# Will this change to a Trainium2 kernel pass its check?

The kernel runs 3 model parts in a row (jina, sd15, granite350) on the 8 cores of one Trainium2 chip. It is written with Tile and Bass and kept as a source tree under src/, which a build step joins into one file. The check builds it, runs it in the instruction-level simulator with the race detector on, and compares the outputs with a reference. The source before the change passes.

## The change

~~~diff
--- a/src/common/arena.py
+++ b/src/common/arena.py
@@ -21,7 +21,6 @@
     "granite_rows": (176, 13),
     "granite_rotation": (206, 1.75),
     "granite_keys": (190, 16),
-    "sd15_memory": (190, 6),
 }
 class Region:
     def __init__(self, arena, start, size):
--- a/src/common/stream.py
+++ b/src/common/stream.py
@@ -1,3 +1,7 @@
+def blocks(tensor, dst, src, width=256):
+    n = dst.shape[-1]
+    cut = lambda ap, a: ap[:, a : min(n, a + width)] if len(ap.shape) == 2 else ap[:, :, a : min(n, a + width)]
+    return [(tensor, cut(dst, a), cut(src, a)) for a in range(0, n, width)]
 class Stream:
     def __init__(self, k):
         self.k = k
--- a/src/granite/load.py
+++ b/src/granite/load.py
@@ -1,3 +1,4 @@
+from src.common.stream import blocks
 from src.granite.config import PAIRS
 TILED = "(t p) c -> p t c"
 STEP = PAIRS // 4
@@ -13,5 +14,5 @@
 def weights(k, names, after):
     t = k.granite
     tensors = {"q": t.wq, "k": t.wk, "v": t.wv, "o": t.wo, "gate": t.w_gate, "up": t.w_up, "down": t.w_down}
-    k.stream.load("g_load_w", [_weight(k, tensors[x], x) for x in names], after=after)
+    k.stream.load("g_load_w", [load for x in names for load in blocks(*_weight(k, tensors[x], x))], after=after)
 
--- a/src/jina/attend.py
+++ b/src/jina/attend.py
@@ -50,20 +50,15 @@
         s.dve(k.dve.tensor_scalar(out=diag[:], in0=k.const.eye[:], scalar1=t.inv[b][:], scalar2=None, op0=ALU.mult))
 def turn(k, u):
     t, b, b4, b5, pt, diag = k.jina, u.b, k.ps.b4, k.ps.b5, k.jina.pt[u.d], k.jina.diag[u.d]
-    with Section(k, "j_turn", pt, b4) as s:
+    with Section(k, "j_turn", pt) as s:
         at = lambda j: slice(128 * j, 128 * j + 128)
-        for j in range(4):
-            last = mm.turn(k, b4[:, at(j)], t.p[b][:, at(j)], diag[:])
-        n = s.pe(last)
-        k.act.wait_ge(s.PE, n)
-        s.act(k.act.copy(out=pt[:, 0:512], in_=b4[:]))
-        for j in range(2):
-            last = mm.turn(k, b5[:, at(j)], t.p[b][:, at(4 + j)], diag[:])
-        s.out(s.PE, s.pe(last), t.p[b], diag, b5)
-def leave(k, u):
-    pt, b5 = k.jina.pt[u.d], k.ps.b5
-    with Section(k, "j_leave", pt, b5) as s:
-        s.dve(k.dve.tensor_copy(out=pt[:, 512:768], in_=b5[:, 0:256]))
+        for bank, first, count in ((b4, 0, 4), (b5, 4, 2)):
+            for j in range(count):
+                last = mm.turn(k, bank[:, at(j)], t.p[b][:, at(first + j)], diag[:])
+            n = s.pe(last)
+            k.act.wait_ge(s.PE, n)
+            s.out(s.ACT, s.act(k.act.copy(out=pt[:, 128 * first : 128 * (first + count)], in_=bank[:, 0 : 128 * count])), bank)
+        s.out(s.PE, n, t.p[b], diag)
 def mix(k, u):
     t, p, pt, half = k.jina, u.p, k.jina.pt[u.d], u.p.part.half
     bank = k.ps.b6 if u.c == 2 else k.ps.b7
@@ -77,11 +72,7 @@
         blocks = 128 // half
         dst = p.mix[:, blocks * u.i : blocks * (u.i + 1), :]
         split = lambda ap: ap.rearrange("p (s i) -> p s i", i=half)
-        if u.c == 1:
-            k.act.wait_ge(s.PE, n)
-            s.act(k.act.activation(out=dst[:, :, 0:half], in_=split(bank[:, 0:128]), func=ACT.Identity, bias=vectors.column(k, "jina_b_v", 0, 128)))
-        else:
-            k.dve.wait_ge(s.PE, n)
-            bias = vectors.column(k, "jina_b_v", 1, 64)
-            s.dve(k.dve.tensor_scalar(out=dst[0:64, :, half : 2 * half], in0=split(out), scalar1=bias, scalar2=None, op0=ALU.add))
+        k.act.wait_ge(s.PE, n)
+        part, src, rows = (dst[:, :, 0:half], bank[:, 0:128], 128) if u.c == 1 else (dst[0:64, :, half : 2 * half], out, 64)
+        s.act(k.act.activation(out=part, in_=split(src), func=ACT.Identity, bias=vectors.column(k, "jina_b_v", u.c - 1, rows)))
 
--- a/src/jina/load.py
+++ b/src/jina/load.py
@@ -1,4 +1,5 @@
 from concourse import bass
+from src.common.stream import blocks
 TILED = "(t p) c -> p t c"
 def _weight(k, w, x):
     return w, w[:], k.ins[f"jina_w_{x}"][:, :].rearrange(TILED, p=128)
@@ -22,7 +23,8 @@
             loads.append((t.xo, t.xo[at : at + p.half, :], rows[bass.ds(k.pid, 1), parity][0]))
             at += p.half
     wo = ins["jina_w_o"][:, :].rearrange("(g r) f -> r g f", r=192)
-    loads += [(t.wo_ab, t.wo_ab[:], wo[0:128]), (t.wo_c, t.wo_c[0:64], wo[128:192])]
-    loads += [_weight(k, w, x) for w, x in ((t.w_gate, "gate"), (t.w_up, "up"), (t.w_down, "down"))]
+    loads += blocks(t.wo_ab, t.wo_ab[:], wo[0:128]) + blocks(t.wo_c, t.wo_c[0:64], wo[128:192])
+    for w, x in ((t.w_gate, "gate"), (t.w_up, "up"), (t.w_down, "down")):
+        loads += blocks(*_weight(k, w, x))
     k.stream.load("j_load_own", loads)
 
--- a/src/jina/qkv.py
+++ b/src/jina/qkv.py
@@ -24,9 +24,13 @@
         for f in range(6):
             last = mm.turn(k, bank[:, 128 * f : 128 * f + 128], t.x[i][:, 128 * f : 128 * f + 128], k.const.eye[:])
         n = s.pe(last)
-        k.dve.wait_ge(s.PE, n)
-        src = bank[:, 0:768].rearrange("p (f r) -> p f r", f=6)
-        free.append((s.DVE, s.dve(k.dve.tensor_copy(out=t.x_t[:, :, 128 * i : 128 * i + 128], in_=src))))
+        dst, src = t.x_t[:, :, 128 * i : 128 * i + 128], bank[:, 0:768].rearrange("p (f r) -> p f r", f=6)
+        if i % 2:
+            k.act.wait_ge(s.PE, n)
+            free.append((s.ACT, s.act(k.act.copy(out=dst, in_=src))))
+        else:
+            k.dve.wait_ge(s.PE, n)
+            free.append((s.DVE, s.dve(k.dve.tensor_copy(out=dst, in_=src))))
 def _features(k, ps, w, lo, hi, n):
     t = k.jina
     for a in range(0, n, 512):
--- a/src/schedule.py
+++ b/src/schedule.py
@@ -88,8 +88,6 @@
             j_attend.scores(k, u[n + 1], pair[(n + 1) % 2])
         if n < 9:
             j_attend.weigh(k, u[n], pair[n % 2])
-        if n >= 2:
-            j_attend.leave(k, u[n - 2])
         if 1 <= n < 10:
             j_attend.invert(k, u[n - 1])
             j_attend.turn(k, u[n - 1])
@@ -109,8 +107,8 @@
     exchange.scatter(k, rest.mix_in[:], rest.mix[:], "side")
     ffn.table(k, ffn.TANH)
     j_mixer.add_bias(k, crit)
-    s_memory.make(k)
-    warm(k, ps.P0, 5)
+    _keys(k, 6, (ps.P0, 0), (ps.b4, 0), (ps.b5, 0))
+    warm(k, ps.P0, 3)
     there = token.new(k)
     banks = (ps.b7[:], 0), (ps.P1[:, 0:512], 0), (ps.P1[:, 512:1024], 1)
     ffn.whole(k, j_mixer.net(k, crit), (ps.P1, ps.b6, ps.b7), banks, there)
@@ -118,9 +116,8 @@
     g_load.past_keys(k, 1, None)
     ffn.table(k, ffn.LOGS)
     exchange.scatter(k, crit.sums[:], crit.all[:])
+    s_memory.make(k)
     exchange.gather(k, k.sd15.cross[:], k.sd15.pack[:], "side")
-    j_mixer.project(k, rest)
-    norm.center(k, j_mixer.job(k, rest, "a"))
     vectors.make(k, 1, ps.b4)
     j_mixer.total(k, crit)
     g_load.weights(k, "q", token.drop(k))
@@ -132,14 +129,13 @@
     drip = lambda n: lambda: _drip(k, n)
     _norm(k, s_own.first_job(k, crit.y_t), lambda: warm(k, ps.P1, 3, 512), lambda: None)
     exchange.gather(k, every, t.h[:].rearrange(FLAT))
-    norm.finish(k, j_mixer.job(k, rest, "a"))
+    j_mixer.project(k, rest)
+    norm.layer(k, j_mixer.job(k, rest, "a"))
     exchange.gather(k, rest.all[:], rest.x1_b[:].rearrange(FLAT), "side")
     s_own.residual(k, crit.y_t)
-    rows_out.turn(k, crit.y_t, crit.y, 6, 32, ps.P0)
-    turn(3)()
     s_own.scores(k)
     g_load.weights(k, "kv", token.drop(k))
-    turn(3)()
+    turn(4)()
     s_own.values(k)
     exchange.scatter(k, sums, every)
     k.drip = ffn.drip(k, j_mixer.net(k, rest))
@@ -148,7 +144,7 @@
     ffn.table(k, ffn.LOGS)
     s_cross.total(k)
     g_load.weights(k, "o", token.drop(k))
-    _norm(k, s_cross.job(k, "c"), drip(3), lambda: None)
+    norm.layer(k, s_cross.job(k, "c"))
     s_cross.add_bias(k, "sd15_b_co")
     s_cross.scores(k)
     ffn.table(k, ffn.TANH)
@@ -157,18 +153,19 @@
     ffn.table(k, ffn.LOGS)
     s_cross.project(k)
     g_keys.rotation(k)
-    _norm(k, s_cross.job(k, "m"), drip(3), lambda: None)
+    norm.layer(k, s_cross.job(k, "m"))
+    rows_out.turn(k, crit.y_t, crit.y, 6, 32, ps.P0)
     exchange.gather(k, every, t.h[:].rearrange(FLAT))
     rows_out.send(k, "j_crit", crit.y, 32, 768, k.outs[0][0:256, :])
     ffn.table(k, ffn.TANH)
     s_cross.add_bias(k, "sd15_b_down")
     j_mixer.add_bias(k, rest)
-    drip(9)()
+    drip(12)()
     there = token.new(k)
     ffn.whole(k, s_feed.net(k), (ps.P1, ps.b6, ps.b7), ((ps.b7[:], 0), (ps.P1[:, 0:512], 0), (ps.P1[:, 512:1024], 1)), there)
     g_load.past_values(k, 0, 3, there)
     exchange.scatter(k, sums, every)
-    drip(9)()
+    drip(12)()
     ffn.table(k, ffn.LOGS)
     s_feed.total(k)
     g_load.past_values(k, 3, 4, token.drop(k))
@@ -177,16 +174,16 @@
     t, ps, rest, crit = k.granite, k.ps, k.jina.rest, k.jina.crit
     every, sums = t.all[:, :, 0:128], t.sums[:, :, 0:128]
     g_project.start(k, k.sd15.y_t)
-    _keys(k, 4, (ps.P0, 0), (ps.b7, 0))
+    _keys(k, 2, (ps.P0, 0), (ps.b7, 0))
     norm.rms(k, g_project.job(k, "a"))
     _keys(k, 2, (ps.P0, 0), (ps.b7, 0))
     g_project.project(k)
-    _keys(k, 4, (ps.P0, 0), (ps.b7, 0))
-    _drip(k, 4)
+    _keys(k, 2, (ps.P0, 0), (ps.b7, 0))
+    _drip(k, 3)
     g_attend.scores(k)
-    _drip(k, 5)
+    _drip(k, 6)
     g_attend.weights(k)
-    _drip(k, 60)
+    _drip(k, 9)
     exchange.scatter(k, rest.sums[:], rest.all[:], "side")
     g_attend.values(k)
     rows_out.turn(k, k.sd15.y_t, k.sd15.y, 5, 32, ps.P0)
--- a/src/sd15/load.py
+++ b/src/sd15/load.py
@@ -1,3 +1,4 @@
+from src.common.stream import blocks
 TILED = "(t p) c -> p t c"
 def memory(k):
     t, ins = k.sd15, k.ins
@@ -12,11 +13,11 @@
 def cross(k, after):
     t, (_, _, cq) = k.sd15, _weight(k, k.sd15.wcq, "cq")
     co = k.ins["sd15_w_co"][:, :].rearrange("(h e) c -> e h c", h=8)
-    k.stream.load("s_load_cross", [(t.wcq, t.wcq[:, :, 0:640], cq), (t.wco, t.wco[:], co)], after=after)
+    k.stream.load("s_load_cross", blocks(t.wcq, t.wcq[:, :, 0:640], cq) + blocks(t.wco, t.wco[:], co), after=after)
 def feed(k, after):
     t, down = k.sd15, k.ins["sd15_w_down"]
-    k.stream.load("s_load_feed", [
-        _weight(k, t.w_gate, "gate"), _weight(k, t.w_up, "up"),
-        (t.w_down, t.w_down[:, 0:2, :], down[0:256, :].rearrange(TILED, p=128)), (t.w_down, t.w_down[0:64, 2, :], down[256:320, :]),
-    ], after=after)
+    loads = [*blocks(*_weight(k, t.w_gate, "gate")), *blocks(*_weight(k, t.w_up, "up"))]
+    loads += blocks(t.w_down, t.w_down[:, 0:2, :], down[0:256, :].rearrange(TILED, p=128))
+    loads += blocks(t.w_down, t.w_down[0:64, 2, :], down[256:320, :])
+    k.stream.load("s_load_feed", loads, after=after)
 
--- a/src/sd15/plan.py
+++ b/src/sd15/plan.py
@@ -10,7 +10,7 @@
     t.wo = w.place("s_wo", [WIDTH, D])
     t.w_gate, t.w_up = (w.place(f"s_w_{x}", [128, TILES, 320]) for x in ("gate", "up"))
     t.w_down = w.place("s_w_down", [128, 3, D])
-    m = arena.region("sd15_memory")
+    m = arena.region("jina_rows", jina.rest.scratch)
     t.mem, t.mem_t = m.place("s_mem", [128, 768]), m.place("s_mem_t", [128, 6, 128])
     t.wck, t.wcv = (m.place(f"s_wc{x}", [128, 6, WIDTH]) for x in "kv")
     t.pack = m.place("s_pack", [128, MEM + WIDTH])
~~~

## Review

The change moves the sd15 memory tiles into region jina_rows at jina.rest.scratch and reorders the schedule. What regions, sizes and placement rules does arena.py define?

~~~text
$ cat -n src/common/arena.py | sed -n '1,80p'
1	from types import SimpleNamespace
2	from concourse import mybir
3	F32, BF16 = mybir.dt.float32, mybir.dt.bfloat16
4	SIZE = 212768
5	BANK = 512
6	KB = 1024
7	MAP = {
8	    "const": (0, 6),
9	    "jina_weights": (6, 27),
10	    "granite_feed": (6, 12),
11	    "tokens": (33, 0.25),
12	    "jina_rows": (33.25, 59.75),
13	    "jina_attn": (93, 66),
14	    "sd15_rows": (93, 6.25),
15	    "granite_past": (99.25, 16),
16	    "granite_wq": (119, 16),
17	    "granite_wo": (135, 16),
18	    "granite_wkv": (151, 8),
19	    "sd15_weights": (159, 31),
20	    "granite_values": (159, 16),
21	    "granite_rows": (176, 13),
22	    "granite_rotation": (206, 1.75),
23	    "granite_keys": (190, 16),
24	    "sd15_memory": (190, 6),
25	}
26	class Region:
27	    def __init__(self, arena, start, size):
28	        self.arena, self.start, self.size, self.used = arena, start, size, 0
29	    def place(self, name, shape, dtype=BF16):
30	        nbytes = 4 if dtype == F32 else 2
31	        for n in shape[1:]:
32	            nbytes *= n
33	        at = self.used
34	        self.used = -(-(at + nbytes) // 32) * 32
35	        assert self.used <= self.size, f"{name}: {self.used} bytes, the region has {self.size}"
36	        return self.arena.nc.alloc_sbuf_tensor_at(name, list(shape), dtype, offset=self.arena.base + self.start + at)
37	class Arena:
38	    def __init__(self, nc):
39	        self.nc = nc
40	        self.base = -(-nc.sbuf_base // 32) * 32
41	        nc.alloc_sbuf_tensor("arena", [128, SIZE], mybir.dt.uint8)
42	        self.ps = SimpleNamespace()
43	        for i in range(2):
44	            setattr(self.ps, f"P{i}", nc.alloc_psum_tensor(f"P{i}", [128, 2 * BANK], F32))
45	        for i in range(4, 8):
46	            setattr(self.ps, f"b{i}", nc.alloc_psum_tensor(f"b{i}", [128, BANK], F32))
47	        self.consts, self.tokens = self.region("const"), self.region("tokens")
48	    def region(self, name, skip=0):
49	        start, size = (int(n * KB) for n in MAP[name])
50	        assert start + size <= SIZE, name
51	        return Region(self, start + skip, size - skip)
~~~

A region is a start plus a skip, and its assert checks one region's own size; sd15_memory lay at 190 KB with granite_keys at the same start, and jina_rows runs from 33.25 KB for 59.75 KB. Which lines of src/ open a region, place a tile or set a scratch offset?

~~~text
$ grep -rnE '\.region\(|\.place\(|scratch|\.skip' src
src/schedule.py:27:    k.const = consts.place(k.arena)
src/schedule.py:28:    k.jina = j_plan.place(k.arena)
src/schedule.py:29:    k.sd15 = s_plan.place(k.arena, k.jina)
src/schedule.py:30:    k.granite = g_plan.place(k.arena, k.jina)
src/common/arena.py:47:        self.consts, self.tokens = self.region("const"), self.region("tokens")
src/common/consts.py:10:    c.eye, c.ones = r.place("eye", [128, 128]), r.place("ones", [128, 128])
src/common/consts.py:11:    c.ramp = r.place("ramp", [128, 128], F32)
src/common/consts.py:12:    c.sign = r.place("sign", [128, 1], F32)
src/common/consts.py:13:    c.sign_row, c.own_row = r.place("sign_row", [1, 1], F32), r.place("own_row", [1, 4])
src/common/consts.py:14:    c.eps = {e: r.place(f"eps{e}", [128, 1], F32) for e in (1e-05, 1e-06)}
src/common/consts.py:15:    c.raw = [r.place(f"vec_raw{i}", [128, 128]) for i in range(2)]
src/common/consts.py:16:    c.vec = [r.place(f"vec{i}", [128, 128], F32) for i in range(2)]
src/common/token.py:5:    return r.place(f"token{r.used}", [1, 1], F32)
src/jina/plan.py:6:    _attention(t, arena.region("jina_attn"))
src/jina/plan.py:7:    w = arena.region("jina_weights")
src/jina/plan.py:8:    t.wo_ab, t.wo_c = (w.place(f"j_wo_{x}", [128, 4, D]) for x in ("ab", "c"))
src/jina/plan.py:9:    t.w_gate, t.w_up = (w.place(f"j_w_{x}", [128, TILES, HIDDEN]) for x in ("gate", "up"))
src/jina/plan.py:10:    t.w_down = w.place("j_w_down", [128, HIDDEN // 128, D])
src/jina/plan.py:11:    r = arena.region("jina_rows")
src/jina/plan.py:15:    t.xo = r.place("j_xo", [96, D])
src/jina/plan.py:16:    t.xo_t = r.place("j_xo_t", [128, TILES, 96], F32)
src/jina/plan.py:17:    t.y_s = r.place("s_y", [32, 640])
src/jina/plan.py:20:    t.x = [r.place(f"j_x{i}", [128, D]) for i in range(6)]
src/jina/plan.py:21:    t.x_t = r.place("j_x_t", [128, TILES, D])
src/jina/plan.py:22:    t.wq, t.wk, t.wv = (r.place(f"j_w{x}", [128, TILES, 192]) for x in "qkv")
src/jina/plan.py:24:    t.gap = r.place("j_gap", [128, 2, 640], F32)
src/jina/plan.py:26:    third = r.place("j_s2", [128, D], F32), r.place("j_p2", [128, D])
src/jina/plan.py:28:    t.slope = r.place("j_slope", [128, 3], F32)
src/jina/plan.py:29:    t.bias = [r.place(f"j_bias{c}", [128, 2, 640], F32) for c in range(3)]
src/jina/plan.py:30:    t.k_ab, t.k_c = r.place("j_k_ab", [128, D]), r.place("j_k_c", [64, D])
src/jina/plan.py:31:    t.q_ab, t.q_c = r.place("j_q_ab", [128, 384]), r.place("j_q_c", [64, 384])
src/jina/plan.py:32:    t.v = r.place("j_v", [128, 6, 192])
src/jina/plan.py:33:    t.s = [*(r.place(f"j_s{i}", [128, D], F32) for i in range(2)), third[0]]
src/jina/plan.py:34:    t.p = [*(r.place(f"j_p{i}", [128, D]) for i in range(2)), third[1]]
src/jina/plan.py:35:    t.pt = [r.place(f"j_pt{i}", [128, D]) for i in range(2)]
src/jina/plan.py:36:    t.diag = [r.place(f"j_diag{i}", [128, 128]) for i in range(2)]
src/jina/plan.py:37:    t.low, t.sum, t.inv = ([r.place(f"j_{x}{i}", [128, 1], F32) for i in range(3)] for x in ("low", "sum", "inv"))
src/jina/plan.py:40:    p.mix = r.place(f"j_mix_{n}", [128, 8, rows])
src/jina/plan.py:41:    p.mix_in = r.place(f"j_mix_in_{n}", [128, 8, rows])
src/jina/plan.py:42:    p.x1 = r.place(f"j_x1_{n}", [128, TILES, rows], F32)
(100 lines in all)
~~~

The list, cut at 40 lines, names the place calls of the constants and the plans at src/schedule.py lines 27 to 30 and shows src/jina/plan.py opening jina_rows at line 11, but it did not show where scratch is set. Where is jina.rest.scratch set, and which jina tiles lie from there on?

~~~text
$ cat -n src/jina/plan.py | sed -n '1,70p'
1	from types import SimpleNamespace
2	from src.common.arena import F32
3	from src.jina.config import CRIT, D, HIDDEN, REST, TILES
4	def place(arena):
5	    t = SimpleNamespace(crit=SimpleNamespace(part=CRIT), rest=SimpleNamespace(part=REST))
6	    _attention(t, arena.region("jina_attn"))
7	    w = arena.region("jina_weights")
8	    t.wo_ab, t.wo_c = (w.place(f"j_wo_{x}", [128, 4, D]) for x in ("ab", "c"))
9	    t.w_gate, t.w_up = (w.place(f"j_w_{x}", [128, TILES, HIDDEN]) for x in ("gate", "up"))
10	    t.w_down = w.place("j_w_down", [128, HIDDEN // 128, D])
11	    r = arena.region("jina_rows")
12	    for p in (t.crit, t.rest):
13	        _rows(p, r)
14	        _feed(p, r)
15	    t.xo = r.place("j_xo", [96, D])
16	    t.xo_t = r.place("j_xo_t", [128, TILES, 96], F32)
17	    t.y_s = r.place("s_y", [32, 640])
18	    return t
19	def _attention(t, r):
20	    t.x = [r.place(f"j_x{i}", [128, D]) for i in range(6)]
21	    t.x_t = r.place("j_x_t", [128, TILES, D])
22	    t.wq, t.wk, t.wv = (r.place(f"j_w{x}", [128, TILES, 192]) for x in "qkv")
23	    at = r.used
24	    t.gap = r.place("j_gap", [128, 2, 640], F32)
25	    after, r.used = r.used, at
26	    third = r.place("j_s2", [128, D], F32), r.place("j_p2", [128, D])
27	    r.used = after
28	    t.slope = r.place("j_slope", [128, 3], F32)
29	    t.bias = [r.place(f"j_bias{c}", [128, 2, 640], F32) for c in range(3)]
30	    t.k_ab, t.k_c = r.place("j_k_ab", [128, D]), r.place("j_k_c", [64, D])
31	    t.q_ab, t.q_c = r.place("j_q_ab", [128, 384]), r.place("j_q_c", [64, 384])
32	    t.v = r.place("j_v", [128, 6, 192])
33	    t.s = [*(r.place(f"j_s{i}", [128, D], F32) for i in range(2)), third[0]]
34	    t.p = [*(r.place(f"j_p{i}", [128, D]) for i in range(2)), third[1]]
35	    t.pt = [r.place(f"j_pt{i}", [128, D]) for i in range(2)]
36	    t.diag = [r.place(f"j_diag{i}", [128, 128]) for i in range(2)]
37	    t.low, t.sum, t.inv = ([r.place(f"j_{x}{i}", [128, 1], F32) for i in range(3)] for x in ("low", "sum", "inv"))
38	def _rows(p, r):
39	    n, rows = p.part.name, p.part.rows
40	    p.mix = r.place(f"j_mix_{n}", [128, 8, rows])
41	    p.mix_in = r.place(f"j_mix_in_{n}", [128, 8, rows])
42	    p.x1 = r.place(f"j_x1_{n}", [128, TILES, rows], F32)
43	    p.x1_b = r.place(f"j_x1_b_{n}", [128, TILES, rows])
44	    p.all = r.place(f"j_all_{n}", [128, 8, TILES * rows])
45	    p.sums = r.place(f"j_sums_{n}", [128, 8, TILES * rows])
46	    p.y_t = r.place(f"j_y_t_{n}", [128, TILES, rows])
47	    p.y = r.place(f"j_y_{n}", [rows, D])
48	    p.z, p.c, p.w = (r.place(f"j_{x}_{n}", [128, TILES, rows], F32) for x in "zcw")
49	    p.z_b, p.q = (r.place(f"j_{x}_{n}", [128, TILES, rows]) for x in ("z_b", "q"))
50	    p.r = r.place(f"j_r_{n}", [128, 2, rows], F32)
51	def _feed(p, r):
52	    n, rows = p.part.name, p.part.count
53	    p.scratch = r.used
54	    p.big = [[r.place(f"j_f{i}{j}_{n}", [128, rows], F32) for i in range(3)] for j in range(2 if rows == 256 else 1)]
55	    p.hid = [r.place(f"j_hid{m}_{n}", [128, rows]) for m in range(3)]
~~~

The rest scratch holds j_f and j_hid tiles of the rest feed, and the change now lays s_mem, s_mem_t, s_wck, s_wcv and s_pack at the rest scratch. The order of issue is changed at many lines of src/schedule.py, whose lines 28 to 30 place the plans. In what order does the unchanged schedule run the jina and sd15 phases?

~~~text
$ cat -n src/schedule.py | sed -n '1,80p'
1	from src.common import consts, exchange, ffn, norm, rows_out, token, vectors
2	from src.common.ctx import Ctx
3	from src.common.warm import warm
4	from src.granite import attend as g_attend
5	from src.granite import config as granite
6	from src.granite import feed as g_feed
7	from src.granite import keys as g_keys
8	from src.granite import load as g_load
9	from src.granite import plan as g_plan
10	from src.granite import project as g_project
11	from src.jina import attend as j_attend
12	from src.jina import config as jina
13	from src.jina import load as j_load
14	from src.jina import mixer as j_mixer
15	from src.jina import plan as j_plan
16	from src.jina import qkv as j_qkv
17	from src.sd15 import config as sd15
18	from src.sd15 import cross as s_cross
19	from src.sd15 import feed as s_feed
20	from src.sd15 import load as s_load
21	from src.sd15 import memory as s_memory
22	from src.sd15 import own as s_own
23	from src.sd15 import plan as s_plan
24	FLAT = "p m r -> p (m r)"
25	def run(tc, ins, outs):
26	    k = Ctx(tc, ins, outs)
27	    k.const = consts.place(k.arena)
28	    k.jina = j_plan.place(k.arena)
29	    k.sd15 = s_plan.place(k.arena, k.jina)
30	    k.granite = g_plan.place(k.arena, k.jina)
31	    k.vec_rows = vectors.table(jina.VECTORS, sd15.VECTORS + granite.VECTORS)
32	    with tc.manual_schedule():
33	        _begin(k)
34	        _jina(k)
35	        _sd15(k)
36	        _granite(k)
37	def _norm(k, job, gap, rest):
38	    norm.center(k, job)
39	    gap()
40	    norm.finish(k, job)
41	    rest()
42	def _begin(k):
43	    name = lambda layer: [n for n, _ in layer]
44	    t, ps = k.jina, k.ps
45	    j_load.keys(k)
46	    consts.make(k)
47	    k.dve.memset(k.sd15.wcq[:, :, 640:688], 0.0)
48	    k.dve.memset(t.wo_c[64:128], 0.0)
49	    for p in (t.crit, t.rest):
50	        k.dve.memset(p.mix[:], 0.0)
51	    k.pid = k.sp.partition_id()
52	    k.parity = k.sp.snap(k.pid & 1)
53	    j_load.positions(k)
54	    consts.load_own(k)
55	    j_load.others(k)
56	    vectors.load(k, name(jina.VECTORS)[:3], "act")
57	    ffn.table(k, ffn.LOGS)
58	    warm(k, ps.b7, 10)
59	    vectors.load(k, name(jina.VECTORS)[3:], "sp")
60	    j_qkv.turn(k)
61	    j_qkv.keys(k)
62	    consts.spread_own(k, ps.b6)
63	    j_attend.gaps(k)
64	    vectors.make(k, 0, ps.b7)
65	    j_load.own(k)
66	    s_load.memory(k)
67	    s_load.own(k, None)
68	    vectors.load(k, name(sd15.VECTORS + granite.VECTORS), "sp")
69	    g_keys.shift_table(k)
70	    s_load.cross(k, None)
71	    j_qkv.project(k)
72	    j_attend.biases(k)
73	    j_mixer.own_rows(k)
74	    g_load.past_keys(k, 0, None)
75	def _keys(k, n, *banks):
76	    for i in range(n):
77	        k.keys.send(banks[i % len(banks)])
78	def _drip(k, n):
79	    for _ in range(n):
80	        next(k.drip, None)
~~~

The same file holds the phases that the change reorders from line 88 on. Which calls, banks, drips and exchanges follow in the unchanged schedule from line 81 to line 160?

~~~text
$ cat -n src/schedule.py | sed -n '81,160p'
81	def _attention(k):
82	    crit, rest = k.jina.crit, k.jina.rest
83	    u = j_attend.units(crit, 0) + j_attend.units(rest, 3)
84	    pair = (k.ps.P0, k.ps.P1)
85	    j_attend.scores(k, u[0], pair[0])
86	    for n in range(11):
87	        if n < 8:
88	            j_attend.scores(k, u[n + 1], pair[(n + 1) % 2])
89	        if n < 9:
90	            j_attend.weigh(k, u[n], pair[n % 2])
91	        if n >= 2:
92	            j_attend.leave(k, u[n - 2])
93	        if 1 <= n < 10:
94	            j_attend.invert(k, u[n - 1])
95	            j_attend.turn(k, u[n - 1])
96	        if n >= 2:
97	            j_attend.mix(k, u[n - 2])
98	        if n == 4:
99	            exchange.scatter(k, crit.mix_in[:], crit.mix[:])
100	def _jina(k):
101	    t, ps = k.jina, k.ps
102	    crit, rest = t.crit, t.rest
103	    k.keys = g_keys.drip(k)
104	    next(k.keys)
105	    _attention(k)
106	    j_mixer.project(k, crit)
107	    _norm(k, j_mixer.job(k, crit, "a"), lambda: warm(k, ps.P1, 3, 512), lambda: warm(k, ps.P1, 2, 512))
108	    exchange.gather(k, crit.all[:], crit.x1_b[:].rearrange(FLAT))
109	    exchange.scatter(k, rest.mix_in[:], rest.mix[:], "side")
110	    ffn.table(k, ffn.TANH)
111	    j_mixer.add_bias(k, crit)
112	    s_memory.make(k)
113	    warm(k, ps.P0, 5)
114	    there = token.new(k)
115	    banks = (ps.b7[:], 0), (ps.P1[:, 0:512], 0), (ps.P1[:, 512:1024], 1)
116	    ffn.whole(k, j_mixer.net(k, crit), (ps.P1, ps.b6, ps.b7), banks, there)
117	    s_load.feed(k, there)
118	    g_load.past_keys(k, 1, None)
119	    ffn.table(k, ffn.LOGS)
120	    exchange.scatter(k, crit.sums[:], crit.all[:])
121	    exchange.gather(k, k.sd15.cross[:], k.sd15.pack[:], "side")
122	    j_mixer.project(k, rest)
123	    norm.center(k, j_mixer.job(k, rest, "a"))
124	    vectors.make(k, 1, ps.b4)
125	    j_mixer.total(k, crit)
126	    g_load.weights(k, "q", token.drop(k))
127	    _norm(k, j_mixer.job(k, crit, "m"), lambda: warm(k, ps.P1, 3, 512), lambda: None)
128	def _sd15(k):
129	    t, ps, rest, crit = k.sd15, k.ps, k.jina.rest, k.jina.crit
130	    every, sums = t.all[:, :, 0:160], t.sums[:, :, 0:160]
131	    turn = lambda n: lambda: _keys(k, n, (ps.P0, 0), (ps.b4, 0), (ps.b5, 0))
132	    drip = lambda n: lambda: _drip(k, n)
133	    _norm(k, s_own.first_job(k, crit.y_t), lambda: warm(k, ps.P1, 3, 512), lambda: None)
134	    exchange.gather(k, every, t.h[:].rearrange(FLAT))
135	    norm.finish(k, j_mixer.job(k, rest, "a"))
136	    exchange.gather(k, rest.all[:], rest.x1_b[:].rearrange(FLAT), "side")
137	    s_own.residual(k, crit.y_t)
138	    rows_out.turn(k, crit.y_t, crit.y, 6, 32, ps.P0)
139	    turn(3)()
140	    s_own.scores(k)
141	    g_load.weights(k, "kv", token.drop(k))
142	    turn(3)()
143	    s_own.values(k)
144	    exchange.scatter(k, sums, every)
145	    k.drip = ffn.drip(k, j_mixer.net(k, rest))
146	    ffn.table(k, ffn.TANH)
147	    drip(9)()
148	    ffn.table(k, ffn.LOGS)
149	    s_cross.total(k)
150	    g_load.weights(k, "o", token.drop(k))
151	    _norm(k, s_cross.job(k, "c"), drip(3), lambda: None)
152	    s_cross.add_bias(k, "sd15_b_co")
153	    s_cross.scores(k)
154	    ffn.table(k, ffn.TANH)
155	    drip(3)()
156	    s_cross.values(k)
157	    ffn.table(k, ffn.LOGS)
158	    s_cross.project(k)
159	    g_keys.rotation(k)
160	    _norm(k, s_cross.job(k, "m"), drip(3), lambda: None)
~~~

Lines 81 to 160 showed the old order, with s_memory.make at line 112 between j_mixer.add_bias and ffn.whole, and drip steps of the rest feed spread over it. The change adds several s.out calls in j_turn and removes the section of j_leave altogether. What units, sections and waits does the unchanged src/jina/attend.py hold around turn, leave and mix?

~~~text
$ cat -n src/jina/attend.py | sed -n '1,80p'
1	from types import SimpleNamespace
2	from concourse import mybir
3	from src.common import mm, vectors
4	from src.common.section import Section
5	ACT, ALU = mybir.ActivationFunctionType, mybir.AluOpType
6	def gaps(k):
7	    t = k.jina
8	    with Section(k, "j_gaps", t.gap, k.const.sign) as s:
9	        n = s.pool(k.pool.iota(t.gap[:], [[0, 2], [2, 640]], base=-512, channel_multiplier=-2, allow_small_or_imprecise_dtypes=True))
10	        k.act.wait_ge(s.POOL, n)
11	        s.act(k.act.activation(out=t.gap[:, 0, :], in_=t.gap[:, 0, :], func=ACT.Abs))
12	        s.act(k.act.activation(out=t.gap[:, 1, :], in_=t.gap[:, 1, :], func=ACT.Abs, bias=k.const.sign[:]))
13	def biases(k):
14	    t = k.jina
15	    with Section(k, "j_bias", t.gap, t.slope, *t.bias) as s:
16	        for c in range(3):
17	            s.dve(k.dve.tensor_scalar(out=t.bias[c][:], in0=t.gap[:], scalar1=t.slope[:, c : c + 1], scalar2=None, op0=ALU.mult))
18	def window(slot):
19	    return slice(256 - 128 * slot, 640 - 128 * slot)
20	def units(p, first):
21	    return [
22	        SimpleNamespace(p=p, i=i, slot=slot, c=c, b=(first + 3 * i + c) % 3, d=(first + 3 * i + c) % 2)
23	        for i, slot in enumerate(p.part.slots) for c in range(3)
24	    ]
25	def scores(k, u, bank):
26	    t = k.jina
27	    rows = slice(64, 128) if u.c == 1 else slice(0, 64)
28	    q, key = (t.q_c, t.k_c) if u.c == 2 else (t.q_ab, t.k_ab)
29	    with Section(k, "j_scores", q, key, bank) as s:
30	        for lo, hi in ((0, 512), (512, 768)):
31	            last = k.pe.matmul(bank[:, lo:hi], lhsT=q[rows, 128 * u.slot : 128 * u.slot + 128], rhs=key[rows, lo:hi], start=True, stop=True)
32	        s.pe(last)
33	def weigh(k, u, bank):
34	    t, b = k.jina, u.b
35	    both = lambda ap: ap.rearrange("p (a j) -> p a j", a=2)
36	    with Section(k, "j_weigh", t.bias[u.c], t.s[b], t.low[b]) as s:
37	        d = s.dve(k.dve.tensor_tensor_reduce(
38	            out=both(t.s[b][:]), in0=both(bank[:, 0:768]), in1=t.bias[u.c][:, :, window(u.slot)],
39	            scale=-1.0, scalar=3.0e38, op0=ALU.add, op1=ALU.min, accum_out=t.low[b][:],
40	        ))
41	        s.out(s.DVE, d, bank)
42	        k.act.wait_ge(s.DVE, d)
43	        a = s.act(k.act.activation(out=t.p[b][:], in_=t.s[b][:], func=ACT.Exp, bias=t.low[b][:], scale=-1.0, accum_out=t.sum[b][:]))
44	        s.out(s.ACT, a, t.p[b], t.sum[b])
45	def invert(k, u):
46	    t, b, diag = k.jina, u.b, k.jina.diag[u.d]
47	    with Section(k, "j_invert", t.sum[b], t.inv[b], diag, k.const.eye) as s:
48	        d = s.dve(k.dve.reciprocal(out=t.inv[b][:], in_=t.sum[b][:]))
49	        k.dve.wait_ge(s.DVE, d)
50	        s.dve(k.dve.tensor_scalar(out=diag[:], in0=k.const.eye[:], scalar1=t.inv[b][:], scalar2=None, op0=ALU.mult))
51	def turn(k, u):
52	    t, b, b4, b5, pt, diag = k.jina, u.b, k.ps.b4, k.ps.b5, k.jina.pt[u.d], k.jina.diag[u.d]
53	    with Section(k, "j_turn", pt, b4) as s:
54	        at = lambda j: slice(128 * j, 128 * j + 128)
55	        for j in range(4):
56	            last = mm.turn(k, b4[:, at(j)], t.p[b][:, at(j)], diag[:])
57	        n = s.pe(last)
58	        k.act.wait_ge(s.PE, n)
59	        s.act(k.act.copy(out=pt[:, 0:512], in_=b4[:]))
60	        for j in range(2):
61	            last = mm.turn(k, b5[:, at(j)], t.p[b][:, at(4 + j)], diag[:])
62	        s.out(s.PE, s.pe(last), t.p[b], diag, b5)
63	def leave(k, u):
64	    pt, b5 = k.jina.pt[u.d], k.ps.b5
65	    with Section(k, "j_leave", pt, b5) as s:
66	        s.dve(k.dve.tensor_copy(out=pt[:, 512:768], in_=b5[:, 0:256]))
67	def mix(k, u):
68	    t, p, pt, half = k.jina, u.p, k.jina.pt[u.d], u.p.part.half
69	    bank = k.ps.b6 if u.c == 2 else k.ps.b7
70	    rows = slice(64, 128) if u.c == 1 else slice(0, 64)
71	    out = bank[0:64, 384:512] if u.c == 2 else bank[rows, 0:128]
72	    with Section(k, "j_mix", t.v, bank, *([k.const.vec[0], p.mix] if u.c else [])) as s:
73	        n = s.pe(mm.acc(k, out, ((t.v[:, j, 64 * u.c : 64 * u.c + 64], pt[:, 128 * j : 128 * j + 128]) for j in range(6))))
74	        s.out(s.PE, n, pt)
75	        if u.c == 0:
76	            return
77	        blocks = 128 // half
78	        dst = p.mix[:, blocks * u.i : blocks * (u.i + 1), :]
79	        split = lambda ap: ap.rearrange("p (s i) -> p s i", i=half)
80	        if u.c == 1:
~~~

Section (attend.py line 4) is the object that k.ps banks and tiles are handed to in the changed turn, and its meaning decides whether several s.out calls are sound. Open hazards: memory tiles against rest feed tiles; the j_pt halves after j_leave goes; drip counts; the later project of rest. What does a Section wait for, and what does out release?

~~~text
$ cat -n src/common/section.py | sed -n '1,40p'
1	class Section:
2	    def __init__(self, k, name, *used):
3	        self.used, self.ended, self.done, self.total = used, [], {}, {}
4	        self.PE, self.ACT, self.DVE, self.POOL = k.sems
5	        self._body = k.tc.tile_critical(name=name, done=self.done)
6	    def __enter__(self):
7	        self._body.__enter__()
8	        return self
9	    def __exit__(self, kind, *rest):
10	        if kind is None:
11	            for sem, n in self.total.items():
12	                self.done.setdefault((sem, n), []).extend(t[:] for t in self.used)
13	        return self._body.__exit__(kind, *rest)
14	    def out(self, sem, count, *tensors):
15	        self.done.setdefault((sem, count), []).extend(t[:] for t in tensors)
16	    def _count(self, sem, inst):
17	        inst.then_inc(sem, 1)
18	        self.total[sem] = self.total.get(sem, 0) + 1
19	        return self.total[sem]
20	    def pe(self, inst):
21	        return self._count(self.PE, inst)
22	    def act(self, inst):
23	        return self._count(self.ACT, inst)
24	    def dve(self, inst):
25	        return self._count(self.DVE, inst)
26	    def pool(self, inst):
27	        return self._count(self.POOL, inst)
~~~

A Section files its used tiles under the final count of each engine, and out files a tile under a given count; the changed turn would file b4 under ACT count 1 of 2. The docs may describe done in prose: where in docs/ are done, tile_critical and the waits of later users spelled out?

~~~text
$ grep -rnE 'done=|done\[|`done`|in done|tile_critical' docs
(library or docs, not printed)
~~~

The grep pointed to docs/trainium-docs/programming-models/02-tile.md, lines 118 to 160: with done=, values count from the section's entry, and a tile listed at more than one value counts as finished once every one of them has been reached. What do those lines require of overlapping memory?

~~~text
$ cat -n docs/trainium-docs/programming-models/02-tile.md | sed -n '116,166p'
(library or docs, not printed)
~~~

Those lines showed, for sections with done=, that tensors which alloc_sbuf_tensor_at placed on shared bytes under different names are aliases, whose accesses Tile orders at the edges of a body and outside of it (not within it) like overlapping accesses to one tensor, except for a tensor whose SBTensorHandle the kernel builds itself. The new schedule drips 9, 3, 12, 12, 3, 6 and 9 steps, 54 in all, before the scatter call on rest.sums and rest.all. How many steps does ffn.drip yield?

~~~text
$ cat -n src/common/ffn.py | sed -n '81,140p'
81	def _leave(k, s, net, tiles, bank, at, on_act):
82	    src = bank[:, 0 : net.n * len(tiles)].rearrange("p (m r i) -> p m r i", m=len(tiles), r=8)
83	    dst = net.out[:, tiles[0] : tiles[-1] + 1]
84	    if at:
85	        (k.act if on_act else k.dve).wait_ge(s.PE, at)
86	    if on_act:
87	        return s.act(k.act.mul(dst, src, 0.5))
88	    return s.dve(k.dve.tensor_scalar(out=dst, in0=src, scalar1=0.5, scalar2=None, op0=ALU.mult))
89	def drip(k, net):
90	    ps = k.ps
91	    for m in range(len(net.widths)):
92	        for weights, bank, then in ((net.gate, ps.b4, _drip_gate), (net.up, ps.b5, _drip_up)):
93	            lo, w = sum(net.widths[:m]), net.widths[m]
94	            for f in range(net.tiles):
95	                with Section(k, "ffn_drip", net.every, weights, bank) as s:
96	                    s.pe(k.pe.matmul(bank[0:w], lhsT=weights[:, f, lo : lo + w], rhs=net.x(f), start=f == 0, stop=f == net.tiles - 1, skip_group_check=True))
97	                if f == net.tiles - 1:
98	                    then(k, net, m)
99	                yield
100	    for m in range(net.tiles):
101	        bank = (ps.b4, ps.b5)[m % 2]
102	        for unit in range(len(net.widths)):
103	            with Section(k, "ffn_drip", net.hid[unit], net.down, bank) as s:
104	                s.pe(_sums(k, net, unit, (m,), bank[:]))
105	            if unit == len(net.widths) - 1:
106	                with Section(k, "ffn_leave", net.every, bank) as s:
107	                    _leave(k, s, net, (m,), bank[:], None, m % 2 == 0)
108	            yield
109	def _drip_gate(k, net, m):
110	    g, q, u = net.tmp[m % len(net.tmp)]
111	    with Section(k, "ffn_gate", g, q, u, vectors.tile_of(k, f"{net.name}_b_gate"), k.ps.b4) as s:
112	        _gate(k, s, net, m, k.ps.b4[:], None)
113	def _drip_up(k, net, m):
114	    with Section(k, "ffn_up", *net.tmp[m % len(net.tmp)], net.hid[m], vectors.tile_of(k, f"{net.name}_b_up"), k.ps.b5) as s:
115	        _up(k, s, net, m, k.ps.b5[:], None, None, None)
116	def total(k, parts, out):
117	    return mm.acc(k, out, ((k.const.eye[:], parts[:, r, :]) for r in range(8)))
~~~

The memory tiles' room at rest scratch and the steps of the drip depend on sizes. What values do the REST rows and count, HIDDEN, TILES and the widths of the jina net carry?

~~~text
$ grep -rnE '^[A-Z_, ]+ = |widths|tmp=|Part\(|SimpleNamespace\(name|\.(mem|mem_t|wck|wcv|pack)\b' src
src/schedule.py:24:FLAT = "p m r -> p (m r)"
src/schedule.py:121:    exchange.gather(k, k.sd15.cross[:], k.sd15.pack[:], "side")
src/common/norm.py:4:ACT, ALU = mybir.ActivationFunctionType, mybir.AluOpType
src/common/arena.py:4:SIZE = 212768
src/common/arena.py:5:BANK = 512
src/common/arena.py:6:KB = 1024
src/common/arena.py:7:MAP = {
src/common/consts.py:6:ALU = mybir.AluOpType
src/common/vectors.py:3:REPEATED = ("granite350_cos", "granite350_sin")
src/common/vectors.py:8:        for name, widths in layer:
src/common/vectors.py:9:            rows[name] = (tile, at, widths)
src/common/vectors.py:10:            at += len(widths)
src/common/vectors.py:16:        tile, at, widths = k.vec_rows[name]
src/common/vectors.py:20:        elif len(set(widths)) == 1:
src/common/vectors.py:21:            loads.append((raw, raw[at : at + len(widths), 0 : widths[0]], src[:].rearrange("(a w) -> a w", w=widths[0])))
src/common/vectors.py:23:            for i, w in enumerate(widths):
src/common/ffn.py:4:ACT, ALU = mybir.ActivationFunctionType, mybir.AluOpType
src/common/ffn.py:5:TANH, LOGS = "exp_and_others", "natural_log_exp_and_others"
src/common/ffn.py:14:    lo, w = sum(net.widths[:m]), net.widths[m]
src/common/ffn.py:17:    w, n = net.widths[m], net.n
src/common/ffn.py:29:    w, n = net.widths[m], net.n
src/common/ffn.py:41:    w, n = net.widths[m], net.n
src/common/ffn.py:50:    ps, n, units = k.ps, net.n, len(net.widths)
src/common/ffn.py:74:    n, w = net.n, net.widths[unit]
src/common/ffn.py:78:            start=unit == 0 and i == 0, stop=unit == len(net.widths) - 1, skip_group_check=True,
src/common/ffn.py:91:    for m in range(len(net.widths)):
src/common/ffn.py:93:            lo, w = sum(net.widths[:m]), net.widths[m]
src/common/ffn.py:102:        for unit in range(len(net.widths)):
src/common/ffn.py:105:            if unit == len(net.widths) - 1:
src/common/exchange.py:1:GROUP = [list(range(8))]
src/common/softmax.py:2:ACT, ALU, AX = mybir.ActivationFunctionType, mybir.AluOpType, mybir.AxisListType
src/jina/config.py:2:D, TILES, HIDDEN, HEAD = 768, 6, 384, 64
src/jina/config.py:3:EPS = 1e-05
src/jina/config.py:4:SHARDS = {
src/jina/config.py:12:VECTORS = [
src/jina/config.py:21:CRIT = Part("crit", 0, 256, (0,))
src/jina/config.py:22:REST = Part("rest", 256, 512, (1, 2))
src/jina/mixer.py:6:ACT, ALU = mybir.ActivationFunctionType, mybir.AluOpType
src/jina/mixer.py:53:        name="jina", act="gelu", tiles=TILES, widths=(128, 128, 128), n=8 * p.part.rows, x=lambda f: x[:, f], every=p.all,
src/jina/mixer.py:54:        gate=t.w_gate, up=t.w_up, down=t.w_down, tmp=p.big, hid=p.hid, out=x,
(89 lines in all)
~~~

HIDDEN 384 and three widths of 128 with six tiles give 3 × 12 + 6 × 3 = 54 steps, equal to the new count; REST holds 512 columns, so rest's f tiles take 3 × 2048 bytes. A unit of drip spends six steps on b4, six on b5 and later its down steps one bank per tile. After nine steps b5 is at three of six, and s_cross.scores and the finish of the norm of job c now come there rather than at twelve. Open: other users of b4 and b5 while drip sums stand there, and any name clash with the new function blocks. Where do b4, b5 or blocks occur in src/?

~~~text
$ grep -rnE '\bblocks\b|\bb[45]\b' src
src/schedule.py:124:    vectors.make(k, 1, ps.b4)
src/schedule.py:131:    turn = lambda n: lambda: _keys(k, n, (ps.P0, 0), (ps.b4, 0), (ps.b5, 0))
src/common/ffn.py:92:        for weights, bank, then in ((net.gate, ps.b4, _drip_gate), (net.up, ps.b5, _drip_up)):
src/common/ffn.py:101:        bank = (ps.b4, ps.b5)[m % 2]
src/common/ffn.py:111:    with Section(k, "ffn_gate", g, q, u, vectors.tile_of(k, f"{net.name}_b_gate"), k.ps.b4) as s:
src/common/ffn.py:112:        _gate(k, s, net, m, k.ps.b4[:], None)
src/common/ffn.py:114:    with Section(k, "ffn_up", *net.tmp[m % len(net.tmp)], net.hid[m], vectors.tile_of(k, f"{net.name}_b_up"), k.ps.b5) as s:
src/common/ffn.py:115:        _up(k, s, net, m, k.ps.b5[:], None, None, None)
src/jina/mixer.py:8:    return (k.ps.P1, k.ps.b6) if p.part.first == 0 else (k.ps.P0, k.ps.b5)
src/jina/attend.py:52:    t, b, b4, b5, pt, diag = k.jina, u.b, k.ps.b4, k.ps.b5, k.jina.pt[u.d], k.jina.diag[u.d]
src/jina/attend.py:53:    with Section(k, "j_turn", pt, b4) as s:
src/jina/attend.py:56:            last = mm.turn(k, b4[:, at(j)], t.p[b][:, at(j)], diag[:])
src/jina/attend.py:59:        s.act(k.act.copy(out=pt[:, 0:512], in_=b4[:]))
src/jina/attend.py:61:            last = mm.turn(k, b5[:, at(j)], t.p[b][:, at(4 + j)], diag[:])
src/jina/attend.py:62:        s.out(s.PE, s.pe(last), t.p[b], diag, b5)
src/jina/attend.py:64:    pt, b5 = k.jina.pt[u.d], k.ps.b5
src/jina/attend.py:65:    with Section(k, "j_leave", pt, b5) as s:
src/jina/attend.py:66:        s.dve(k.dve.tensor_copy(out=pt[:, 512:768], in_=b5[:, 0:256]))
src/jina/attend.py:77:        blocks = 128 // half
src/jina/attend.py:78:        dst = p.mix[:, blocks * u.i : blocks * (u.i + 1), :]
src/jina/qkv.py:15:    used = (t.x_t, t.wq, t.wk, t.wv, t.k_ab, t.k_c, t.q_ab, t.q_c, t.v, k.const.vec[0], ps.P0, ps.P1, ps.b4, ps.b5, ps.b6, ps.b7)
src/jina/qkv.py:40:    n = s.pe(_features(k, ps.b4, t.wq, 0, 128, 384))
src/jina/qkv.py:42:    q = s.dve(k.dve.tensor_scalar(out=t.q_ab[:], in0=ps.b4[:, 0:384], scalar1=col("jina_b_q", 0, 128), scalar2=0.125, op0=ALU.add, op1=ALU.mult))
src/jina/qkv.py:46:    n = s.pe(_features(k, ps.b5, t.wq, 128, 192, 384))
src/jina/qkv.py:48:    s.dve(k.dve.tensor_scalar(out=t.q_c[:], in0=ps.b5[0:64, 0:384], scalar1=col("jina_b_q", 1, 64), scalar2=0.125, op0=ALU.add, op1=ALU.mult))
src/jina/qkv.py:49:    for i, bank in enumerate((ps.b6, ps.b7, ps.b4)):
src/jina/qkv.py:50:        if bank is ps.b4:
src/sd15/memory.py:5:    t, eye, wide, b4 = k.sd15, k.const.eye, k.ps.P0, k.ps.b4
src/sd15/memory.py:6:    with Section(k, "s_memory", t.mem, t.mem_t, t.wck, t.wcv, t.pack, eye, wide, b4) as s:
src/sd15/memory.py:14:        keys, values = b4[0:WIDTH, 0:MEM], b4[:, MEM : MEM + WIDTH]
~~~

The grep, with 30 lines, shows blocks as a local name in attend.py alone and no b4 or b5 user in granite or in sd15 beyond memory.py and the key sends, so the half sums stay untouched. Size of s_pack, s_load.memory and the release of an exchange source were not read in full. Does the check on the changed kernel bear out the trace?

## Verdict

1. Memory tiles move onto rest.scratch, under rest's f tiles. Both are placed by alloc_sbuf_tensor_at under different names, so Tile orders them as aliases outside a section's body and at its edges. s_memory and its gather come before k.drip starts; the first gate write is at step 6. MEM and WIDTH were not printed, so the exact end is open; it likely stays within 3 × 2048 bytes. Release of s_pack after its gather stays open, likely covered.
2. j_leave goes. j_turn now files b4 at ACT 1, b5 and pt at ACT 2, and p, diag and pt at PE 2; values count from section entry.
3. Drip: 9 + 3 + 12 + 12 + 3 + 6 + 9 = 54 = 3 × 12 + 3 × 6 steps, so rest.all is complete at its scatter. Gates 6, 18 and 30 run under TANH.
4. rest's project and norm use P0 and b5, before the drip.
5. Largest risk: at nine steps b5 is half summed while s_cross.scores and the norm run, closed by the b4/b5 grep.

Forecast: passes.

## The check

~~~text
tile_stack_jina_sd15_granite350.py: 36 modules, 1511 lines
Relative error of output 0 in the simulator: 3.980e-03
Relative error of output 1 in the simulator: 7.099e-03
Relative error of output 2 in the simulator: 7.398e-03
1 passed
~~~

## What the pass rests on

The check passed with 3 outputs within 7.4e-03, which bears out the verdict but not its reasons. The choice that counts most is likely the bytes for the memory tiles: rest scratch is idle until the first drip gate, while crit scratch is written by ffn.whole ahead of s_memory.make. Does the kernel fail when the tiles lie on crit scratch?

The change lays s_mem, s_wck and s_wcv on jina.rest.scratch, whose f tiles are first written at drip step 6, after s_memory.make has read the loads. On jina.crit.scratch the loads of schedule line 66 would share bytes with the crit f tiles, which ffn.whole writes before s_memory.make, now moved behind it. No order between the two brings lost contents back, so the turn of s_mem should read bytes last written through a crit f tile: a bad read.

~~~diff
--- a/src/sd15/plan.py
+++ b/src/sd15/plan.py
@@ -10,7 +10,7 @@
     t.wo = w.place("s_wo", [WIDTH, D])
     t.w_gate, t.w_up = (w.place(f"s_w_{x}", [128, TILES, 320]) for x in ("gate", "up"))
     t.w_down = w.place("s_w_down", [128, 3, D])
-    m = arena.region("jina_rows", jina.rest.scratch)
+    m = arena.region("jina_rows", jina.crit.scratch)
     t.mem, t.mem_t = m.place("s_mem", [128, 768]), m.place("s_mem_t", [128, 6, 128])
     t.wck, t.wcv = (m.place(f"s_wc{x}", [128, 6, WIDTH]) for x in "kv")
     t.pack = m.place("s_pack", [128, MEM + WIDTH])
~~~

Bad read: the build should pass, then the simulator should stop in s_memory on a PE read of s_mem, in src/sd15/memory.py, with a message of potentially conflicting bytes from a crit f tile, on all cores likely.

~~~text
tile_stack_jina_sd15_granite350.py: 36 modules, 1511 lines
E   concourse.bass_interp.WorkerFailure: Worker process crashed during simulation: 1 (exit code 1), 2 (exit code 1), 3 (exit code 1), 4 (exit code 1), 5 (exit code 1), 6 (exit code 1), 7 (exit code 1), 8 (exit code 1)
E   Worker 1 raised RuntimeError: Attempt to read data for sbuf tensor timed_kernel/s_mem_205 (id: 118) accessed memory that's potentially conflicting with
E     - timed_kernel/j_f00_crit_164 (debug: Some(OpDebugInfo(OpDebugInfoData { op_name: None, tensorizer_id: None, filename: Some("tile_stack_jina_sd15_granite350.py"), lineno: Some(38), bass_funcname: Some("common_arena__Region.place"), kernel_name: Some("test_tile_stack_jina_sd15_granite350:timed_kernel"), 
E    [len(self.mem_ids) = 195]
E   caused by RuntimeError: in instruction I-1369: OpDebugInfo(OpDebugInfoData { op_name: None, tensorizer_id: None, filename: Some("tile_stack_jina_sd15_granite350.py"), lineno: Some(200), bass_funcname: Some("common_mm__turn"), kernel_name: Some("test_tile_stack_jina_sd15_granite350:timed_kernel"), 
E   (The other workers' errors are in this exception's `raised`, and on stderr.)
1 failed
~~~

## Why

In the version that passed, src/sd15/plan.py puts s_mem at jina.rest.scratch, where the rest feed's f tiles start. s_load.memory is issued at schedule line 66, s_memory.make reads s_mem, and k.drip, whose gate step writes those f tiles, is created later. In the run with jina.crit.scratch as the sole edit, ffn.whole of crit stands between load and read, and the run stopped in common_mm__turn on s_mem bytes potentially conflicting with j_f00_crit. No run isolates the drip steps, the counts in j_turn or the block loads, nor keeps s_mem at 190 KB, where granite_keys starts, with six key sends ahead of s_memory.make. What held, before the change and in the version that passed, was s_mem read with no other tile on its bytes written since its load; what failed was a crit f tile written in between.

Read before the verdict: src/common/arena.py:1-80, src/jina/plan.py:1-70, src/schedule.py:1-80, src/schedule.py:81-160, src/jina/attend.py:1-80, src/common/section.py:1-40, docs/trainium-docs/programming-models/02-tile.md:116-166, src/common/ffn.py:81-140.
